# Will this change to a Trainium2 kernel pass its check?

The kernel runs 3 model parts in a row (vith, stable3, phimoe) on the 8 cores of one Trainium2 chip. It is written with Tile and Bass and kept as a source tree under src/, which a build step joins into one file. The check builds it, runs it in the instruction-level simulator with the race detector on, and compares the outputs with a reference. The source before the change passes.

## The change

~~~diff
--- a/src/common/exchange.py
+++ b/src/common/exchange.py
@@ -1,14 +1,16 @@
 from src.common.ctx import CORES
 class Exchange:
     def __init__(self, k):
-        self.k, self.tc = k, k.tc
-    def _run(self, out, in_, stream, **form):
-        with self.tc.collective(replica_groups=[CORES], shared_outs=[out], sems=1, stream=stream) as cc:
-            (recv,) = cc.sems
-            inc = cc.remote_dma_broadcast_einops(out, in_, remote_sem=recv, **form)
-            cc.wait_inc(recv, inc, acquire=[out])
-    def gather(self, out, in_, pattern, stream=None):
-        self._run(out, in_, stream, repeat=pattern)
-    def scatter(self, out, in_, pattern, stream=None, sizes=None):
-        self._run(out, in_, stream, rearrange=pattern, sizes=sizes)
+        self.k, self.n = k, 0
+    def _run(self, out, in_, out_tile, in_tile, **form):
+        tc, nc = self.k.tc, self.k.nc
+        first, self.n = self.n == 0, self.n + 1
+        got, sent = tc.alloc_semaphore(f"got{self.n}"), tc.alloc_semaphore(f"sent{self.n}")
+        extra = {"bir_kernel_barrier": [CORES]} if first else {}
+        with tc.tile_critical(name=f"exchange{self.n}", done={(got, 16): [out_tile], (sent, nc.gpsimd.remote_dma_broadcast_local_sem_inc): [in_tile]}):
+            nc.gpsimd.remote_dma_broadcast_einops(out, in_, remote_sem=got, local_sem=sent, **extra, **form)
+    def gather(self, out, in_, pattern, out_tile, in_tile):
+        self._run(out, in_, out_tile, in_tile, repeat=pattern)
+    def scatter(self, out, in_, pattern, out_tile, in_tile, sizes=None):
+        self._run(out, in_, out_tile, in_tile, rearrange=pattern, sizes=sizes)
 
--- a/src/phimoe/finish.py
+++ b/src/phimoe/finish.py
@@ -3,12 +3,12 @@
 def run(k):
     nc = k.nc
     parts = k.sb("p.parts", [128, 8, 2, c.OWN])
-    k.exchange.scatter(parts[:].rearrange("p r j f -> p r (j f)"), k["p.part"][:].rearrange("p s j f -> p s (j f)"), "R p S f -> S p R f", stream="p.part")
+    k.exchange.scatter(parts[:].rearrange("p r j f -> p r (j f)"), k["p.part"][:].rearrange("p s j f -> p s (j f)"), "R p S f -> S p R f", parts, k["p.part"])
     ps = k.ps("mid", [128, 2, c.OWN])
     for r in range(8):
         nc.tensor.matmul(ps[:], lhsT=k.consts.eye[:], rhs=parts[:, r], start=r == 0, stop=r == 7)
     y = k.sb("p.y", [128, 2, c.OWN])
     nc.vector.tensor_tensor(y[:], ps[:], k["s.y"][:, 0:2, 0 : c.OWN], op=ALU.add)
-    k.exchange.gather(k["y2"], y[:], "R p j c -> S (j p) (R c)", stream="y2")
-    nc.sync.dma_start(out=k.outs[2][:, :], in_=k["y2"])
+    k.exchange.gather(k["y2"][:, :], y[:], "R p j c -> S (j p) (R c)", k["y2"][:, :], y)
+    nc.sync.dma_start(out=k.outs[2][:, :], in_=k["y2"][:, :])
 
--- a/src/phimoe/norm_in.py
+++ b/src/phimoe/norm_in.py
@@ -8,7 +8,7 @@
     for j in range(2):
         nc.vector.bn_stats(st[:, j, :], y[:, j, 0 : c.OWN])
     sts = k.sb("p.sts", [128, 8, 2, 6], F32)
-    k.exchange.gather(sts[:].rearrange("p r j s -> p r (j s)"), st[:].rearrange("p j s -> p (j s)"), "R p f -> S p R f", stream="p.st")
+    k.exchange.gather(sts[:].rearrange("p r j s -> p r (j s)"), st[:].rearrange("p j s -> p (j s)"), "R p f -> S p R f", sts, st)
     mv, rstd, xn = k.sb("p.mv", [128, 2, 2], F32), k.sb("p.rstd", [128, 2], F32), k.sb("p.xn", [128, 2, c.OWN])
     for j in range(2):
         nc.vector.bn_aggr(mv[:, j, :], sts[:, :, j, :])
@@ -19,5 +19,5 @@
     for i, op in enumerate((ALU.mult, ALU.add)):
         nc.vector.tensor_tensor(xn[:], xn[:], cols[:, i, :].unsqueeze(1).to_broadcast([128, 2, c.OWN]), op=op)
     h = k.sb("p.h", [128, 8, 2, c.OWN])
-    k.exchange.gather(h[:].rearrange("p r j f -> p r (j f)"), xn[:].rearrange("p j f -> p (j f)"), "R p f -> S p R f", stream="p.h")
+    k.exchange.gather(h[:].rearrange("p r j f -> p r (j f)"), xn[:].rearrange("p j f -> p (j f)"), "R p f -> S p R f", h, xn)
 
--- a/src/schedule.py
+++ b/src/schedule.py
@@ -31,10 +31,10 @@
     v_load.weights(k)
     v_qkv.begin(k)
     v_fold.projections(k)
-    y0 = k.nc.dram_tensor("y0_all", [3, 256, vc.D], k["dtype"])
-    y1 = k.nc.dram_tensor("y1_all", [2, 256, 2560], k["dtype"])
-    k.t["y0"], k.t["y1"] = [y0[b] for b in range(3)], [y1[b] for b in range(2)]
-    k.t["y2"] = k.nc.dram_tensor("y2_all", [256, 2048], k["dtype"])[:, :]
+    rows = lambda name, width: k.nc.dram_tensor(name, [256, width], k["dtype"])
+    k.t["y0"] = [rows(f"y0_{b}", vc.D) for b in range(3)]
+    k.t["y1"] = [rows(f"y1_{i}", (2048, 512)[i % 2]) for i in range(4)]
+    k.t["y2"] = rows("y2", 2048)
     for t in range(6):
         v_qkv.run(k, t)
     v_load.vectors(k)
@@ -61,7 +61,7 @@
             s_ln.own(k, b - 1)
     for b in vc.ORDER:
         v_finish.rows(k, b)
-        k.nc.sync.dma_start(out=k.outs[0][b * 256 : (b + 1) * 256, :], in_=k["y0"][b])
+        k.nc.sync.dma_start(out=k.outs[0][b * 256 : (b + 1) * 256, :], in_=k["y0"][b][:, :])
     for b in range(2):
         s_load.residual(k, b)
     p_load.gate_up(k)
--- a/src/stable3/attn.py
+++ b/src/stable3/attn.py
@@ -17,7 +17,7 @@
     own = k.sb("s.mown", [128, 3, 256])
     nc.vector.tensor_copy(own[:], tr[:])
     mt = k.sb("s.mt", [128, 8, 3, 256])
-    k.exchange.gather(mt[:].rearrange("p r m t -> p r (m t)"), own[:].rearrange("p m t -> p (m t)"), "R p f -> S p R f", stream="s.mt")
+    k.exchange.gather(mt[:].rearrange("p r m t -> p r (m t)"), own[:].rearrange("p m t -> p (m t)"), "R p f -> S p R f", mt, own)
     nc.vector.tensor_copy(mt[64:128, 0:8:2, 2, :], mt[64:128, 1:8:2, 2, :])
     k.t[f"s.mt{b}"] = mt
 
--- a/src/stable3/ln.py
+++ b/src/stable3/ln.py
@@ -4,7 +4,7 @@
     n = k.sb("s.own", [128, c.CHUNKS, 32])
     norm.columns(k, "s.ln", n[:], k[f"v.y{b + 1}"][:], c.EPS, c.HALF)
     xn = k.sb("s.xn", [128, 8, c.CHUNKS, 32])
-    k.exchange.gather(xn[:].rearrange("p r m t -> p r (m t)"), n[:].rearrange("p m t -> p (m t)"), "R p f -> S p R f", stream="s.xn")
+    k.exchange.gather(xn[:].rearrange("p r m t -> p r (m t)"), n[:].rearrange("p m t -> p (m t)"), "R p f -> S p R f", xn, n)
     k.t[f"s.xn{b}"] = xn
 def joined(k, b):
     h = k.sb("s.h", [128, c.CHUNKS, 8, 32])
--- a/src/stable3/load.py
+++ b/src/stable3/load.py
@@ -33,7 +33,7 @@
         k.sb("s.res", [128, 4, c.OWN])
     res, nc = k["s.res"], k.nc
     pid = nc.sync.partition_id()
-    y0 = k["y0"][b + 1].rearrange("(j p) n -> p j n", p=128)
+    y0 = k["y0"][b + 1][:, :].rearrange("(j p) n -> p j n", p=128)
     nc.sync.dma_start(out=res[:, 2 * b : 2 * b + 2, 0 : c.MAIN], in_=y0[:, :, bass.ds((pid % 5) * c.MAIN, c.MAIN)])
     nc.sync.dma_start(out=res[:, 2 * b : 2 * b + 2, c.MAIN :], in_=y0[:, :, bass.ds(pid * c.REST + (8 * c.MAIN - c.HALF), c.REST)])
 
--- a/src/stable3/out.py
+++ b/src/stable3/out.py
@@ -11,8 +11,10 @@
             r, m = divmod(i, 2) if i < 16 else (2 * (i - 16), 2)
             nc.tensor.matmul(ps[:], lhsT=mt[:, r, m, j * 128 : (j + 1) * 128], rhs=w[:, i, :], start=i == 0, stop=i == c.KO - 1)
         nc.vector.tensor_tensor(y[:, 2 * b + j, :], ps[:], k["s.res"][:, 2 * b + j, :], op=ALU.add)
-    blk = k["y1"][b]
-    k.exchange.gather(blk[:, 0:2048], y[:, 2 * b : 2 * b + 2, 0 : c.MAIN], "R p j c -> S (j p) (R c)", stream="y1")
-    k.exchange.gather(blk[:, 2048:], y[:, 2 * b : 2 * b + 2, c.MAIN :], "R p j c -> S (j p) (R c)", stream="y1")
-    nc.sync.dma_start(out=k.outs[1][b * 256 : (b + 1) * 256, :], in_=blk)
+    main, rest = k["y1"][2 * b], k["y1"][2 * b + 1]
+    k.exchange.gather(main[:, :], y[:, 2 * b : 2 * b + 2, 0 : c.MAIN], "R p j c -> S (j p) (R c)", main[:, :], y)
+    k.exchange.gather(rest[:, :], y[:, 2 * b : 2 * b + 2, c.MAIN :], "R p j c -> S (j p) (R c)", rest[:, :], y)
+    rows = slice(b * 256, (b + 1) * 256)
+    nc.sync.dma_start(out=k.outs[1][rows, 0:2048], in_=main[:, :])
+    nc.sync.dma_start(out=k.outs[1][rows, 2048:], in_=rest[:, :])
 
--- a/src/vith/attn.py
+++ b/src/vith/attn.py
@@ -7,6 +7,6 @@
     out = k.sb("v.mix", [128, 2, c.HEADS, c.E])
     attention.mix(k, c.ATTN, b, p, k["v.rows"][:, :, 2], out)
     got = k.sb("v.mixr", [32, 8, c.WIDTH])
-    k.exchange.scatter(got[:], out[:].rearrange("p j h e -> p j (h e)"), "R (S a) j f -> S (j a) R f", stream="v.mix", sizes={"a": 16})
+    k.exchange.scatter(got[:], out[:].rearrange("p j h e -> p j (h e)"), "R (S a) j f -> S (j a) R f", got, out, sizes={"a": 16})
     k.t[f"v.mixr{b}"] = got
 
--- a/src/vith/finish.py
+++ b/src/vith/finish.py
@@ -17,5 +17,5 @@
         nc.tensor.transpose(tr[:, m, :], y16[:, m, :], k.consts.eye[:])
     out = k.sb("v.yrows", [32, c.D])
     nc.scalar.copy(out[:], tr[:].rearrange("t m p -> t (m p)"))
-    k.exchange.gather(k["y0"][b], out[:], "R t f -> S (R t) f", stream="y0")
+    k.exchange.gather(k["y0"][b][:, :], out[:], "R t f -> S (R t) f", k["y0"][b][:, :], out)
 
--- a/src/vith/mlp.py
+++ b/src/vith/mlp.py
@@ -22,6 +22,6 @@
                 nc.tensor.matmul(ps[:, i, :], lhsT=w[:, t, m + i, :], rhs=hid[:, t, :], start=t == 0, stop=t == c.HT - 1)
         (nc.scalar.copy if m % 4 else nc.vector.tensor_copy)(part[:, :, m : m + 2, :].rearrange("p r m t -> p m r t"), ps[:].rearrange("p m (r t) -> p m r t", r=8))
     parts = k.sb("v.parts", [128, 8, c.CHUNKS, 32])
-    k.exchange.scatter(parts[:].rearrange("p r m t -> p r (m t)"), part[:].rearrange("p s m t -> p s (m t)"), "R p S f -> S p R f", stream="v.part")
+    k.exchange.scatter(parts[:].rearrange("p r m t -> p r (m t)"), part[:].rearrange("p s m t -> p s (m t)"), "R p S f -> S p R f", parts, part)
     k.t[f"v.parts{b}"] = parts
 
--- a/src/vith/out.py
+++ b/src/vith/out.py
@@ -19,7 +19,7 @@
     own = k.sb("v.h2own", [128, c.CHUNKS, 32])
     norm.columns(k, "v.lm", own[:], x2[:], c.EPS, c.D)
     h2 = k.sb("v.h2", [128, 8, c.CHUNKS, 32])
-    k.exchange.gather(h2[:].rearrange("p r m t -> p r (m t)"), own[:].rearrange("p m t -> p (m t)"), "R p f -> S p R f", stream="v.h2")
+    k.exchange.gather(h2[:].rearrange("p r m t -> p r (m t)"), own[:].rearrange("p m t -> p (m t)"), "R p f -> S p R f", h2, own)
     k.t[f"v.h2{b}"] = h2
     x2b = k.sb("v.x2b", [128, c.CHUNKS, 32], F32)
     nc.gpsimd.tensor_tensor(x2b[:], x2[:], k["v.cols"][:, 1, :].unsqueeze(2).to_broadcast([128, c.CHUNKS, 32]), op=ALU.add)
~~~

## Review

The diff replaces tc.collective in src/common/exchange.py by tile_critical with a raw broadcast and new semaphores per exchange. Which calls of exchange, which tiles and which other users of semaphores or gpsimd remote transfers does src hold?

~~~text
$ grep -rnE 'exchange|semaphore|tile_critical|collective|remote_dma|k\.sb\(|def sb|barrier' src
src/main.py:5:from src.common.exchange import Exchange
src/main.py:27:        k.consts, k.exchange, k.stream = Consts(k), Exchange(k), Stream(k)
src/stable3/attn.py:7:    out = k.sb("s.mix", [128, 2, c.HEADS, c.E])
src/stable3/attn.py:17:    own = k.sb("s.mown", [128, 3, 256])
src/stable3/attn.py:19:    mt = k.sb("s.mt", [128, 8, 3, 256])
src/stable3/attn.py:20:    k.exchange.gather(mt[:].rearrange("p r m t -> p r (m t)"), own[:].rearrange("p m t -> p (m t)"), "R p f -> S p R f", stream="s.mt")
src/stable3/fold.py:4:    k.sb("s.w_eff", [128, c.CHUNKS, 2, 480])
src/stable3/fold.py:8:    top = k.sb("s.gain", [128, 3, c.WIDTH], F32)
src/stable3/fold.py:23:    nc.scalar.copy(k.sb("s.bias", [128, 2, 480], F32)[:], ps[:, :, 0:480])
src/stable3/ln.py:4:    n = k.sb("s.own", [128, c.CHUNKS, 32])
src/stable3/ln.py:6:    xn = k.sb("s.xn", [128, 8, c.CHUNKS, 32])
src/stable3/ln.py:7:    k.exchange.gather(xn[:].rearrange("p r m t -> p r (m t)"), n[:].rearrange("p m t -> p (m t)"), "R p f -> S p R f", stream="s.xn")
src/stable3/ln.py:10:    h = k.sb("s.h", [128, c.CHUNKS, 8, 32])
src/stable3/load.py:6:    raw = k.sb("s.cols16", [128, 4, c.CHUNKS])
src/stable3/load.py:10:    nc.gpsimd.tensor_copy(k.sb("s.cols", [128, 2, c.CHUNKS], F32)[:], raw[:, 0:2, :])
src/stable3/load.py:11:    raw = k.sb("s.cs16", [128, 2, 4, c.ROT])
src/stable3/load.py:14:    cs = k.sb("s.cs", [128, 2, 4, 2, c.ROT], F32)
src/stable3/load.py:33:        k.sb("s.res", [128, 4, c.OWN])
src/stable3/qkv.py:6:    attention.prepare(k, k.sb("s.qk", [97, 2 * c.HEADS, c.TOKENS]), k.sb("s.val", [128, 4, c.HEADS, attention.V]), c.HEADS)
src/stable3/qkv.py:11:    a = k.sb("s.rot", [128, 3, 2, c.HEADS, 2 * n], F32)
src/stable3/qkv.py:31:        rows = k.sb("s.rows", [128, 2, c.HEADS, c.E])
src/stable3/out.py:6:        k.sb("s.y", [128, 4, c.OWN])
src/stable3/out.py:15:    k.exchange.gather(blk[:, 0:2048], y[:, 2 * b : 2 * b + 2, 0 : c.MAIN], "R p j c -> S (j p) (R c)", stream="y1")
src/stable3/out.py:16:    k.exchange.gather(blk[:, 2048:], y[:, 2 * b : 2 * b + 2, c.MAIN :], "R p j c -> S (j p) (R c)", stream="y1")
src/schedule.py:77:    k.sb("p.part", [128, 8, 2, 256])
src/common/norm.py:5:    v, t = k.sb(f"{tag}.v", list(out.shape), F32), k.sb(f"{tag}.t", list(out.shape), F32)
src/common/norm.py:17:    st = k.sb(f"{tag}.st", [n, groups, 6], F32)
src/common/norm.py:21:    mv = k.sb(f"{tag}.mv", [n, 2], F32)
src/common/norm.py:23:    rstd = k.sb(f"{tag}.rstd", [n, 1], F32)
src/common/norm.py:31:    both = k.sb(f"{tag}.both", [128, 2, n], F32)
src/common/norm.py:32:    sq = k.sb(f"{tag}.sq", [128, m, n], F32)
src/common/norm.py:38:    mean = k.sb(f"{tag}.mean", [128, 2, n], F32)
src/common/norm.py:40:    var = k.sb(f"{tag}.var", [128, n], F32)
src/common/norm.py:44:    rstd = k.sb(f"{tag}.rstd", [128, n], F32)
src/common/ctx.py:12:        self.arena = self.consts = self.stream = self.exchange = None
src/common/ctx.py:19:    def sb(self, name, shape, dtype=BF):
src/common/arena.py:43:    def sb(self, name, shape, dtype=BF):
src/common/stream.py:6:        t = k.sb(name, shape) if dtype is None else k.sb(name, shape, dtype)
src/common/consts.py:6:        wide = k.sb("c.wide", [128, 128], F32)
src/common/consts.py:8:        self.eye32 = k.sb("c.eye32", [128, 128], F32)
(107 lines in all)
~~~

The printed lines show tiles coming from k.sb, a def sb at src/common/arena.py:43, and some tiles of the diff, such as s.mt and s.xn; the rest is cut off past 40 of 107 lines. How does arena.py place tiles, and how is an old tenant of the bytes freed and ordered against the new one?

~~~text
$ cat -n src/common/arena.py | sed -n '1,75p'
1	from concourse import mybir
2	from src.common.ctx import BF
3	CAPACITY = 212800
4	BANK = 2048
5	def fit(when, bufs, key):
6	    placed, out = [], {}
7	    for name, size, first, last, copies in sorted(bufs, key=lambda b: (key(b), b[0])):
8	        size = -(-size // 32) * 32 * copies
9	        a, b = when[first], when[last]
10	        assert a <= b, name
11	        at = 0
12	        for lo, hi in sorted((o, o + s) for o, s, x, y in placed if x <= b and a <= y):
13	            if at + size <= lo:
14	                break
15	            at = max(at, hi)
16	        placed.append((at, size, a, b))
17	        out[name] = at
18	    return out, max(o + s for o, s, _, _ in placed)
19	def solve(stages, bufs):
20	    when = {s: i for i, s in enumerate(stages)}
21	    span = lambda b: when[b[3]] - when[b[2]] + 1
22	    size = lambda b: b[1] * b[4]
23	    keys = (lambda b: -size(b), lambda b: (-span(b), -size(b)), lambda b: -span(b) * size(b), lambda b: (span(b) < len(stages) - 1, -size(b)))
24	    out, top = min((fit(when, bufs, key) for key in keys), key=lambda f: f[1])
25	    most = max((sum(-(-b[1] // 32) * 32 * b[4] for b in bufs if when[b[2]] <= i <= when[b[3]]), s) for s, i in when.items())
26	    assert top <= CAPACITY, f"the plan needs {top} bytes of {CAPACITY}; the fullest stage holds {most}"
27	    return out
28	class Arena:
29	    def __init__(self, tc, stages, bufs, banks):
30	        names = [b[0] for b in bufs]
31	        assert len(set(names)) == len(names), "a buffer is planned twice"
32	        self.spec = {b[0]: b for b in bufs}
33	        self.offset = solve(stages, bufs)
34	        self.banks = banks
35	        self.sb_cm = tc.tile_pool(name="arena", bufs=1)
36	        self.ps_cm = tc.psum_pool(name="banks", bufs=1)
37	    def __enter__(self):
38	        self.sbuf, self.psum = self.sb_cm.__enter__(), self.ps_cm.__enter__()
39	        return self
40	    def __exit__(self, *exc):
41	        self.ps_cm.__exit__(*exc)
42	        self.sb_cm.__exit__(*exc)
43	    def sb(self, name, shape, dtype=BF):
44	        _, size, _, _, copies = self.spec[name]
45	        need = mybir.dt.size(dtype)
46	        for n in shape[1:]:
47	            need *= n
48	        assert need <= size, f"{name}: {need} bytes, planned {size}"
49	        return self.sbuf.tile(shape, dtype, name=name, tag=name, bufs=copies, offset=self.offset[name])
50	    def ps(self, tag, shape, dtype):
51	        first, copies, banks = self.banks[tag]
52	        pad = [shape[0], banks * BANK // mybir.dt.size(dtype)]
53	        return self.psum.tile(shape, dtype, name=tag, tag=tag, bufs=copies, offset=first * BANK, padded_shape=pad if len(shape) == 2 else None)
~~~

Arena tiles get a fixed offset, and planned lifetimes by stage let disjoint tiles share bytes (src/common/arena.py:12-16, 49); release within a core is left to the Tile pool. Since a raw broadcast writes other cores, what did tc.collective in the diff guard, and where are its code and tile_critical?

~~~text
$ grep -rnE 'def (collective|tile_critical|alloc_semaphore|wait_inc|remote_dma_broadcast)|bir_kernel_barrier|remote_dma_broadcast_local_sem_inc|shared_outs' lib/concourse
(library or docs, not printed)
~~~

The grep in lib/concourse pointed to tile.py:647, a text on the local increment of a broadcast, and to bass.py:811 and integration.py:7088. From tile.py around line 647: what does a tile_critical with done order locally, and what does it say of a write by another core into a tile?

~~~text
$ cat -n lib/concourse/tile.py | sed -n '605,684p'
(library or docs, not printed)
~~~

How does the broadcast use local_sem, remote_sem and the kernel barrier, and does it wait for anything of the peers beyond that barrier?

~~~text
$ cat -n lib/concourse/bass.py | sed -n '800,860p'
(library or docs, not printed)
~~~

The two reads showed that a collective issues a ready signal on the Pool queue; the broadcast wrapper passes its arguments, an optional kernel barrier among them, to the Rust side. Hazards: a remote write over bytes a peer still uses, got and sent counts, Pool order. The diff edits src/schedule.py: in which order do exchanges and stages run?

~~~text
$ cat -n src/schedule.py | sed -n '18,96p'
18	from src.vith import load as v_load
19	from src.vith import mlp as v_mlp
20	from src.vith import out as v_out
21	from src.vith import qkv as v_qkv
22	STAGES = ["start", "v.ln", "v.qkv", "v.attn", "v.out", "v.mlp", "s.attn", "s.out", "p.up", "p.down", "end"]
23	def run(k):
24	    v_load.first_vectors(k)
25	    for t in range(2):
26	        v_load.tile(k, t)
27	    v_load.projections(k)
28	    for t in range(2, 6):
29	        v_load.tile(k, t)
30	    v_load.own_tokens(k)
31	    v_load.weights(k)
32	    v_qkv.begin(k)
33	    v_fold.projections(k)
34	    y0 = k.nc.dram_tensor("y0_all", [3, 256, vc.D], k["dtype"])
35	    y1 = k.nc.dram_tensor("y1_all", [2, 256, 2560], k["dtype"])
36	    k.t["y0"], k.t["y1"] = [y0[b] for b in range(3)], [y1[b] for b in range(2)]
37	    k.t["y2"] = k.nc.dram_tensor("y2_all", [256, 2048], k["dtype"])[:, :]
38	    for t in range(6):
39	        v_qkv.run(k, t)
40	    v_load.vectors(k)
41	    s_load.vectors(k)
42	    p_load.vectors(k)
43	    p_select.prepare(k)
44	    v_fold.up(k)
45	    v_ln.residual(k)
46	    s_load.weights(k)
47	    s_fold.begin(k)
48	    s_fold.bias(k)
49	    for m in range(10):
50	        s_fold.chunk(k, m)
51	    for b in vc.ORDER:
52	        v_attn.run(k, b)
53	    for b in vc.ORDER:
54	        v_out.run(k, b)
55	    s_load.out_weights(k)
56	    for b in vc.ORDER:
57	        v_mlp.up(k, b)
58	        v_mlp.down(k, b)
59	        v_finish.total(k, b)
60	        if b:
61	            s_ln.own(k, b - 1)
62	    for b in vc.ORDER:
63	        v_finish.rows(k, b)
64	        k.nc.sync.dma_start(out=k.outs[0][b * 256 : (b + 1) * 256, :], in_=k["y0"][b])
65	    for b in range(2):
66	        s_load.residual(k, b)
67	    p_load.gate_up(k)
68	    s_qkv.begin(k)
69	    for b in range(2):
70	        s_qkv.run(k, b)
71	        s_attn.run(k, b)
72	    p_load.down(k)
73	    for b in range(2):
74	        s_out.run(k, b)
75	        if b == 0:
76	            p_norm.run(k)
77	    k.sb("p.part", [128, 8, 2, 256])
78	    with k.tc.If(p_select.crowded(k)) as crowded:
79	        p_dense.run(k)
80	    with crowded.Else():
81	        p_sparse.run(k)
82	    p_finish.run(k)
~~~

src/schedule.py:73-82 runs p_norm between the two blocks of s_out, then the rest of phimoe with an If at line 78 ahead of p_finish. Stages like those at line 22 enter the overlap test of arena.py:12. What sizes, stages and copies are planned for the destinations of the exchanges (v.mixr, v.h2, v.parts, s.xn, s.mt, p.sts, p.h, p.parts)?

~~~text
$ grep -rnE '"(v\.mixr|v\.h2|v\.parts|s\.xn|s\.mt|p\.sts|p\.h|p\.parts|p\.xn|v\.part|p\.part|s\.mown|s\.own|v\.h2own|v\.mix|v\.yrows)",.*"(v|s|p|start|end)|"(got|up|down|end|start)"' src
src/main.py:12:CONST_BUFS = [("c.wide", 512, "start", "end", 1), ("c.eye32", 512, "start", "end", 1), ("c.eye", 256, "start", "end", 1), ("c.hide", 512, "start", "end", 1), ("c.zero", 256, "start", "end", 1), ("c.ones", 256, "start", "end", 1),
src/main.py:13:              ("c.upper", 256, "start", "end", 1), ("c.ones_sq", 256, "start", "end", 1), ("c.count", 512, "start", "end", 1)]
src/stable3/plan.py:9:    ("s.cols16", 4 * CH * 2, "start", "v.mlp", 1),
src/stable3/plan.py:10:    ("s.cols", 2 * CH * 4, "start", "v.mlp", 1),
src/stable3/plan.py:11:    ("s.cs16", 2 * 4 * c.ROT * 2, "start", "s.attn", 1),
src/stable3/plan.py:12:    ("s.cs", 2 * 4 * 2 * c.ROT * 4, "start", "s.attn", 1),
src/stable3/plan.py:20:    ("s.own", CH * 32 * 2, "v.mlp", "s.attn", 2),
src/stable3/plan.py:21:    ("s.xn", 8 * CH * 32 * 2, "v.mlp", "s.attn", 2),
src/stable3/plan.py:31:    ("s.mown", 3 * 256 * 2, "s.attn", "s.attn", 2),
src/stable3/plan.py:32:    ("s.mt", 8 * 3 * 256 * 2, "s.attn", "s.out", 2),
src/schedule.py:22:STAGES = ["start", "v.ln", "v.qkv", "v.attn", "v.out", "v.mlp", "s.attn", "s.out", "p.up", "p.down", "end"]
src/vith/plan.py:4:    ("v.w_qkv", 3 * CH * c.WIDTH * 2, "start", "v.qkv", 1),
src/vith/plan.py:5:    ("v.w_o", CH * c.D * 2, "start", "v.out", 1),
src/vith/plan.py:6:    ("v.w_up", CH * c.HT * 128 * 2, "start", "v.mlp", 1),
src/vith/plan.py:7:    ("v.w_down", c.HT * c.D * 2, "start", "v.mlp", 1),
src/vith/plan.py:8:    ("v.w_fold", 3 * CH * c.WIDTH * 2, "start", "v.qkv", 1),
src/vith/plan.py:9:    ("v.b_row", 3 * c.WIDTH * 2, "start", "v.qkv", 1),
src/vith/plan.py:10:    ("v.bias", 3 * c.WIDTH * 4, "start", "v.qkv", 1),
src/vith/plan.py:11:    ("v.cols16", 6 * CH * 2, "start", "v.mlp", 1),
src/vith/plan.py:12:    ("v.cols", 2 * CH * 4, "start", "v.mlp", 1),
src/vith/plan.py:13:    ("v.bup16", c.HT * 2, "start", "v.mlp", 1),
src/vith/plan.py:14:    ("v.bup", c.HT * 4, "start", "v.mlp", 1),
src/vith/plan.py:15:    ("v.x", c.D * 2, "start", "v.attn", 1),
src/vith/plan.py:16:    ("v.xt", c.D * 2, "start", "v.qkv", 6),
src/vith/plan.py:17:    ("v.xn", c.D * 2, "start", "v.qkv", 3),
src/vith/plan.py:18:    ("v.ln.st", 4 * 6 * 4, "start", "v.qkv", 2),
src/vith/plan.py:19:    ("v.ln.mv", 8, "start", "v.qkv", 2),
src/vith/plan.py:20:    ("v.ln.rstd", 4, "start", "v.qkv", 2),
src/vith/plan.py:21:    ("v.xb", CH * 96 * 4, "start", "v.out", 1),
src/vith/plan.py:22:    ("v.h1", CH * 128 * 2, "start", "v.qkv", 3),
src/vith/plan.py:23:    ("v.rows", 6 * 6 * 96 * 2, "start", "v.attn", 1),
src/vith/plan.py:24:    ("v.qk", 4 * T * 2, "start", "v.attn", 1),
src/vith/plan.py:28:    ("v.mix", 2 * c.WIDTH * 2, "v.attn", "v.out", 3),
src/vith/plan.py:29:    ("v.mixr", 8 * c.WIDTH * 2, "v.attn", "v.out", 3),
src/vith/plan.py:40:    ("v.h2own", CH * 32 * 2, "v.attn", "v.out", 3),
src/vith/plan.py:41:    ("v.h2", 8 * CH * 32 * 2, "v.attn", "v.mlp", 3),
src/vith/plan.py:43:    ("v.part", 8 * CH * 32 * 2, "v.mlp", "v.mlp", 2),
src/vith/plan.py:44:    ("v.parts", 8 * CH * 32 * 2, "v.mlp", "v.mlp", 2),
src/vith/plan.py:46:    ("v.yrows", c.D * 2, "v.mlp", "v.mlp", 2),
src/phimoe/plan.py:6:    ("p.cols", 2 * c.OWN * 2, "start", "p.up", 1),
(56 lines in all)
~~~

src/phimoe/norm_in.py and finish.py in the diff take tiles sts, h and parts in one folder, and Arena takes buffers with stages (arena.py:29-33). In src/phimoe/plan.py, what lifetimes and sizes are given to the phimoe tiles?

~~~text
$ cat -n src/phimoe/plan.py | sed -n '1,50p'
1	from src.phimoe import config as c
2	BUFS = [
3	    ("p.w_gate", c.CHUNKS * 2 * c.F * 2, "s.attn", "p.up", 1),
4	    ("p.w_up", c.CHUNKS * 2 * c.F * 2, "s.attn", "p.up", 1),
5	    ("p.w_down", c.KD * c.D * 2, "s.out", "p.up", 1),
6	    ("p.cols", 2 * c.OWN * 2, "start", "p.up", 1),
7	    ("p.gates16", 4 * 2, "start", "p.up", 1),
8	    ("p.gates", 4 * 4, "start", "p.up", 1),
9	    ("p.st", 12 * 4, "s.out", "p.up", 1),
10	    ("p.sts", 8 * 12 * 4, "s.out", "p.up", 1),
11	    ("p.mv", 4 * 4, "s.out", "p.up", 1),
12	    ("p.rstd", 2 * 4, "s.out", "p.up", 1),
13	    ("p.xn", 2 * c.OWN * 2, "s.out", "p.up", 1),
14	    ("p.ln.v", 2 * 4, "s.out", "p.up", 1),
15	    ("p.ln.t", 2 * 4, "s.out", "p.up", 1),
16	    ("p.mask", 4 * 4, "start", "p.up", 1),
17	    ("p.mask16", 4 * 2, "start", "p.up", 1),
18	    ("p.pos", 6 * 4, "start", "p.up", 1),
19	    ("p.most", 4, "start", "p.up", 1),
20	    ("p.count", 4, "start", "p.up", 1),
21	    ("p.take", 2 * 128 * 2, "start", "p.up", 1),
22	    ("p.give16", 2 * 128 * 2, "start", "p.up", 1),
23	    ("p.give", 2 * 128 * 2, "start", "p.up", 1),
24	    ("p.h", 16 * c.TOKENS * 2, "s.out", "p.up", 1),
25	    ("p.picked", c.CHUNKS * 128 * 2, "p.up", "p.up", 1),
26	    ("p.silu", 512 * 4, "p.up", "p.up", 1),
27	    ("p.hidden", 512 * 2, "p.up", "p.up", 1),
28	    ("p.rows", c.D * 2, "p.up", "p.up", 1),
29	    ("p.turned", c.CHUNKS * 128 * 2, "p.up", "p.up", 1),
30	    ("p.silud", c.F * 4, "p.up", "p.up", 2),
31	    ("p.hid", 2 * c.F * 2, "p.up", "p.up", 2),
32	    ("p.hidt", c.KD * 128 * 2, "p.up", "p.up", 2),
33	    ("p.part", 2 * c.D * 2, "p.up", "p.down", 1),
34	    ("p.parts", 8 * 2 * c.OWN * 2, "p.down", "p.down", 1),
35	    ("p.y", 2 * c.OWN * 2, "p.down", "p.down", 1),
36	]
~~~

plan.py:34 plans p.parts for p.down alone while lines 3-32 end at p.up, so arena.py:12 lets them share bytes; v.parts has 2 copies for three blocks. The earlier grep in lib/concourse pointed to tile_rust.pyi:849: does tile_critical with done wait for peers?

~~~text
$ cat -n lib/concourse/tile_rust.pyi | sed -n '846,925p'
(library or docs, not printed)
~~~

From the phimoe plan, the tiles w_gate, w_up, w_down, picked, hidden and rows end at p.up, and schedule.py:81 calls p_sparse.run before p_finish. Which engines read and write them there, up to the write of p.part?

~~~text
$ cat -n src/phimoe/sparse.py | sed -n '1,60p'
1	from src.common.ctx import ACT, ALU, F32
2	from src.phimoe import config as c
3	from src.phimoe.select import N
4	AT = (0, 1, 2, 3, 5, 6, 7)
5	def picked(k):
6	    nc = k.nc
7	    h, take = k["p.h"], k["p.take"]
8	    out = k.sb("p.picked", [128, c.CHUNKS, N])
9	    for q in range(0, c.CHUNKS, 4):
10	        ps = k.ps("mid", [128, 4, N])
11	        for i in range(4):
12	            r, m = divmod(q + i, 2)
13	            for j in range(2):
14	                nc.tensor.matmul(ps[:, i, :], lhsT=h[:, r, j, m * 128 : (m + 1) * 128], rhs=take[:, j, :], start=j == 0, stop=j == 1)
15	        (nc.scalar.copy if q % 8 else nc.vector.tensor_copy)(out[:, q : q + 4, :], ps[:])
16	    return out
17	def hidden(k, x):
18	    nc = k.nc
19	    flat = lambda w: w[:].rearrange("p m x f -> p m (x f)")
20	    both = [k.ps("mid", [128, 8, c.SLOTS]) for _ in range(2)]
21	    for ps, w in zip(both, (flat(k["p.w_gate"]), flat(k["p.w_up"]))):
22	        for q, at in enumerate(AT):
23	            lo, hi = (0, 2) if q == 3 else (q // 4, q // 4 + 1)
24	            for m in range(c.CHUNKS):
25	                nc.tensor.matmul(ps[:, at : at + hi - lo, :], lhsT=w[:, m, q * 128 : (q + 1) * 128], rhs=x[:, m, lo * c.SLOTS : hi * c.SLOTS], start=m == 0, stop=m == c.CHUNKS - 1)
26	    silu = k.sb("p.silu", [128, 8, c.SLOTS], F32)
27	    nc.scalar.activation(silu[:], both[0][:], ACT.Silu)
28	    hid = k.sb("p.hidden", [128, 8, c.SLOTS])
29	    nc.vector.tensor_tensor(hid[:], both[1][:], silu[:], op=ALU.mult)
30	    return hid
31	def down(k, hid):
32	    nc = k.nc
33	    w = k["p.w_down"]
34	    out = k.sb("p.rows", [128, c.D])
35	    steps = [[(hid[:, q], w[:, q]) for q in range(3)] + [(hid[0:64, 3], w[0:64, 3])], [(hid[64:128, 4], w[64:128, 3])] + [(hid[:, q + 1], w[:, q]) for q in range(4, 7)]]
36	    for q in range(0, c.D, 1024):
37	        ps = k.ps("wide", [128, 2, 512])
38	        for i in range(2):
39	            cols = slice(q + 512 * i, q + 512 * i + 512)
40	            for s in range(4):
41	                for x in range(2):
42	                    lhs, rhs = steps[x][s]
43	                    nc.tensor.matmul(ps[64 * x : 64 * x + 64, i, :], lhsT=lhs, rhs=rhs[:, cols], start=s == 0, stop=s == 3)
44	            (nc.scalar.copy if i else nc.vector.tensor_copy)(out[:, cols], ps[:, i, :])
45	    return out
46	def spread(k, rows):
47	    nc = k.nc
48	    part, give = k["p.part"], k["p.give"]
49	    for j in range(2):
50	        for q in range(4):
51	            ps = k.ps("mid", [128, 2, c.OWN])
52	            nc.tensor.matmul(ps[:].rearrange("p s f -> p (s f)"), lhsT=give[:, j, :], rhs=rows[:, q * 512 : (q + 1) * 512], start=True, stop=True)
53	            (nc.scalar.copy if q % 2 else nc.vector.tensor_copy)(part[:, 2 * q : 2 * q + 2, j, :], ps[:])
54	def run(k):
55	    spread(k, down(k, hidden(k, picked(k))))
~~~

The stub at tile_rust.pyi:849 gives only a signature, so peer waits stay unshown; sparse.py:14-53 reads p.h, p.w_gate, p.w_up, p.w_down, p.give on the tensor engine and writes p.rows and p.part on scalar and vector. What do docs say of done, the kernel barrier and peers in a tile_critical that sends?

~~~text
$ grep -rnE 'done=|bir_kernel_barrier|tile_critical.*(send|remote|peer|done)|(peer|other core).*(ready|overwrit|slot|tile)' docs
(library or docs, not printed)
~~~

From plan.py:3-34 the offsets depend on constants and on the buffers live in p.down, which arena.py:12 keeps apart from p.parts. Which constants set these sizes, and which buffers reach p.down or end?

~~~text
$ grep -rnE '^(from|import)? ?.*(\b(TOKENS|OWN|CHUNKS|KD|F|D|KO|SLOTS|ORDER|MAIN|REST)\b.* = |"p\.down"|"end", [0-9]|"p\.up", [0-9]|"s\.out", [0-9])' src
src/main.py:12:CONST_BUFS = [("c.wide", 512, "start", "end", 1), ("c.eye32", 512, "start", "end", 1), ("c.eye", 256, "start", "end", 1), ("c.hide", 512, "start", "end", 1), ("c.zero", 256, "start", "end", 1), ("c.ones", 256, "start", "end", 1),
src/main.py:13:              ("c.upper", 256, "start", "end", 1), ("c.ones_sq", 256, "start", "end", 1), ("c.count", 512, "start", "end", 1)]
src/stable3/config.py:2:TOKENS, D, HALF, E = 512, 2560, 1280, 80
src/stable3/config.py:6:CHUNKS = HALF // 128
src/stable3/config.py:8:MAIN, REST = 256, 64
src/stable3/config.py:9:OWN = MAIN + REST
src/stable3/config.py:10:KO = D // 128
src/stable3/plan.py:5:    ("s.w_o", c.KO * c.OWN * 2, "v.mlp", "s.out", 1),
src/stable3/plan.py:32:    ("s.mt", 8 * 3 * 256 * 2, "s.attn", "s.out", 2),
src/stable3/plan.py:33:    ("s.res", 4 * c.OWN * 2, "s.attn", "s.out", 1),
src/stable3/plan.py:34:    ("s.y", 4 * c.OWN * 2, "s.out", "p.down", 1),
src/schedule.py:22:STAGES = ["start", "v.ln", "v.qkv", "v.attn", "v.out", "v.mlp", "s.attn", "s.out", "p.up", "p.down", "end"]
src/vith/config.py:2:TOKENS, D, E, HID = 768, 1280, 80, 5120
src/vith/config.py:3:BLOCKS, OWN = 3, 32
src/vith/config.py:6:CHUNKS = D // 128
src/vith/config.py:10:ORDER = (1, 2, 0)
src/phimoe/config.py:1:TOKENS, D, F = 256, 2048, 448
src/phimoe/config.py:3:CHUNKS = D // 128
src/phimoe/config.py:4:OWN = D // 8
src/phimoe/config.py:5:KD = EXPERTS * F // 128
src/phimoe/config.py:7:SLOTS = 64
src/phimoe/plan.py:3:    ("p.w_gate", c.CHUNKS * 2 * c.F * 2, "s.attn", "p.up", 1),
src/phimoe/plan.py:4:    ("p.w_up", c.CHUNKS * 2 * c.F * 2, "s.attn", "p.up", 1),
src/phimoe/plan.py:5:    ("p.w_down", c.KD * c.D * 2, "s.out", "p.up", 1),
src/phimoe/plan.py:6:    ("p.cols", 2 * c.OWN * 2, "start", "p.up", 1),
src/phimoe/plan.py:7:    ("p.gates16", 4 * 2, "start", "p.up", 1),
src/phimoe/plan.py:8:    ("p.gates", 4 * 4, "start", "p.up", 1),
src/phimoe/plan.py:9:    ("p.st", 12 * 4, "s.out", "p.up", 1),
src/phimoe/plan.py:10:    ("p.sts", 8 * 12 * 4, "s.out", "p.up", 1),
src/phimoe/plan.py:11:    ("p.mv", 4 * 4, "s.out", "p.up", 1),
src/phimoe/plan.py:12:    ("p.rstd", 2 * 4, "s.out", "p.up", 1),
src/phimoe/plan.py:13:    ("p.xn", 2 * c.OWN * 2, "s.out", "p.up", 1),
src/phimoe/plan.py:14:    ("p.ln.v", 2 * 4, "s.out", "p.up", 1),
src/phimoe/plan.py:15:    ("p.ln.t", 2 * 4, "s.out", "p.up", 1),
src/phimoe/plan.py:16:    ("p.mask", 4 * 4, "start", "p.up", 1),
src/phimoe/plan.py:17:    ("p.mask16", 4 * 2, "start", "p.up", 1),
src/phimoe/plan.py:18:    ("p.pos", 6 * 4, "start", "p.up", 1),
src/phimoe/plan.py:19:    ("p.most", 4, "start", "p.up", 1),
src/phimoe/plan.py:20:    ("p.count", 4, "start", "p.up", 1),
src/phimoe/plan.py:21:    ("p.take", 2 * 128 * 2, "start", "p.up", 1),
(54 lines in all)
~~~

The docs grep pointed to collectives.md:380, which orders a remote DMA into a peer after a handshake whose group holds the peer, since the peer may not have entered the kernel yet, and to 02-tile.md:118-160, on done. The last grep gave F 448, D 2048 and ORDER (1, 2, 0); p.parts' exact offset was not shown. Remaining question: does the missing handshake come out as a data race?

## Verdict

1. exchange.py drops tc.collective for a raw broadcast in tile_critical(done=...); only the first exchange names bir_kernel_barrier.
2. Before, each exchange was a collective, which issues a ready signal (lib/concourse/tile.py:605-628). Now the sender waits for its own tiles; no wait for a peer's readers appears in the lines read.
3. v.parts fires likely: src/vith/plan.py:44 plans 2 copies, ORDER (1, 2, 0) makes 3 blocks, so block 0 likely takes block 1's slot. A sender's local total of block 1 does not prove that peers finished reading it. Whether the s.xn gathers between (schedule.py:60-61) gate the third send was not traced: open.
4. p.parts is planned for p.down (plan.py:34); p.w_gate, p.w_up, p.w_down, p.h and p.rows end at p.up, so arena.py:12 lets them share bytes. A fast core may send while a peer still runs sparse.py:14-53. The exact offset was not derived: open, likely shared.
5. Counts: each exchange has its own got and sent, so different increments meeting one wait is unlikely; the 16 of got was not checked in Rust: open.
6. Pool order, the place of the first barrier after scheduling, and rebase around the If at schedule.py:78: open, weighed lower.
7. The heaviest risk is the unordered remote write over a peer's reads: data race.

Forecast: data race.

## The check

~~~text
tile_stack_vith_stable3_phimoe.py: 35 modules, 1062 lines
E   concourse.bass_interp.WorkerRaceCondition: Worker process crashed during simulation: 1 (exit code 1), 2 (exit code 1), 3 (exit code 1), 4 (exit code 1), 5 (exit code 1), 6 (exit code 1), 7 (exit code 1), 8 (exit code 1)
E   Worker 1 raised bass_rust.RaceCondition: Multi-core race on p.parts_3210: prior op issued by core 0, current op issued by core 3 (detected on core 0)
E   WRITE(p.parts_3210) without proper synchronization with prior op READ(p.w_gate_1988) which is core 0 PE instruction #3002, but this WRITE is only synchronized with core 0 PE instructions through #2937.
E   Prior Instruction I-5540 :  PE Ldweights wait:S[DMAHW4_88]>=80 in=[dt.bfloat16@p.w_gate_1988_set:[[14336, 128], [1, 128]]] tile_size=(128, 128) tile_position=(0, 0)  layer=timed_kernel
E   Current Instruction I-3213 :  PL RemoteDMABroadcastHostgenTriggerAnt wait:S[Activation_88]>=119 out=[dt.bfloat16@p.parts_3210_set:[[4096, 128], [1, 4096]]] in=[dt.bfloat16@p.part_2576_set:[[4096, 128], [1, 4096]]] contiguous_bytes=1024 remote_sem=145 remote_sem_name=got23 local_sem_update=SyncUpdate(sync_type='semaphore', id=146, ant_name='sent23', update_mode='sem-add-imm', update_value=16, update_reg=None) src_stride_d=1024 src_stride_i=262144 src_stride_j=0 dst_stride_s=1024 dst_stride_i=262144 dst_stride_j=0 dim_i=128 dim_j=1 dst_shared=False cce=0 cce_dtype=0 replica_group_size=8 port_peer_only=False  layer=timed_kernel
E   Prior READ AP: PhysicalAccessPattern(ap=[[14336, 128], [1, 128]], offset=0, dtype=dt.bfloat16, dynamic_ap_info=None, memref='p.w_gate_1988', memsetref='p.w_gate_1988_set', shape_register=None, bass_ap=None)
E   Current WRITE AP: PhysicalAccessPattern(ap=[[4096, 128], [1, 512]], offset=1536, dtype=dt.bfloat16, dynamic_ap_info=None, memref='p.parts_3210', memsetref='p.parts_3210_set', shape_register=None, bass_ap=None)
E   Shadow view of prior READ:1128
E   Shadow view of current WRITE:2226
E   Prior Instruction Traceback:
E     File "test_sim_stack_vith_stable3_phimoe.py", line 1161, in test_tile_stack_vith_stable3_phimoe
E       _rtest()
E     File "test_sim_stack_vith_stable3_phimoe.py", line 867, in test_tile_stack_vith_stable3_phimoe
E       _ret = tile_stack_vith_stable3_phimoe_kernel(tc, ins, outs)
E     File "src/main.py:28, in tile_stack_vith_stable3_phimoe_kernel
E       schedule__run(k)
E     File "src/schedule.py:81, in schedule__run
E       phimoe_sparse__run(k)
E     File "src/phimoe/sparse.py:55, in phimoe_sparse__run
E       phimoe_sparse__spread(k, phimoe_sparse__down(k, phimoe_sparse__hidden(k, phimoe_sparse__picked(k))))
E     File "src/phimoe/sparse.py:25, in phimoe_sparse__hidden
E       nc.tensor.matmul(ps[:, at : at + hi - lo, :], lhsT=w[:, m, q * 128 : (q + 1) * 128], rhs=x[:, m, lo * phimoe_config__SLOTS : hi * phimoe_config__SLOTS], start=m == 0, stop=m == phimoe_config__CHUNKS - 1)
E   Current Instruction Traceback:
E     File "test_sim_stack_vith_stable3_phimoe.py", line 1161, in test_tile_stack_vith_stable3_phimoe
E       _rtest()
E     File "test_sim_stack_vith_stable3_phimoe.py", line 867, in test_tile_stack_vith_stable3_phimoe
E       _ret = tile_stack_vith_stable3_phimoe_kernel(tc, ins, outs)
E     File "src/main.py:28, in tile_stack_vith_stable3_phimoe_kernel
E       schedule__run(k)
E     File "src/schedule.py:82, in schedule__run
E       phimoe_finish__run(k)
E     File "src/phimoe/finish.py:6, in phimoe_finish__run
E       k.exchange.scatter(parts[:].rearrange("p r j f -> p r (j f)"), k["p.part"][:].rearrange("p s j f -> p s (j f)"), "R p S f -> S p R f", parts, k["p.part"])
E     File "src/common/exchange.py:15, in scatter
E       self._run(out, in_, out_tile, in_tile, rearrange=pattern, sizes=sizes)
E     File "src/common/exchange.py:11, in _run
E       nc.gpsimd.remote_dma_broadcast_einops(out, in_, remote_sem=got, local_sem=sent, **extra, **form)
E     File "concourse/bass.py", line 830, in remote_dma_broadcast_einops
E   (The other workers' errors are in this exception's `raised`, and on stderr.)
1 failed
~~~

## Finding the cause

The run answered that a data race fires: the p.parts send of core 3 meets core 0's read of p.w_gate at sparse.py:25, through the shared bytes suspected in step 4. Widening the plan of p.parts would part them. Which stable3 tiles end at s.attn or s.out, and with what sizes?

~~~text
$ cat -n src/stable3/plan.py | sed -n '1,40p'
1	from src.stable3 import config as c
2	CH = c.CHUNKS
3	BUFS = [
4	    ("s.w_qkv", 3 * 2 * CH * c.WIDTH * 2, "v.attn", "v.mlp", 1),
5	    ("s.w_o", c.KO * c.OWN * 2, "v.mlp", "s.out", 1),
6	    ("s.w_eff", CH * 2 * 480 * 2, "v.attn", "s.attn", 1),
7	    ("s.bias", 2 * 480 * 4, "v.attn", "s.attn", 1),
8	    ("s.gain", 3 * c.WIDTH * 4, "v.attn", "v.mlp", 2),
9	    ("s.cols16", 4 * CH * 2, "start", "v.mlp", 1),
10	    ("s.cols", 2 * CH * 4, "start", "v.mlp", 1),
11	    ("s.cs16", 2 * 4 * c.ROT * 2, "start", "s.attn", 1),
12	    ("s.cs", 2 * 4 * 2 * c.ROT * 4, "start", "s.attn", 1),
13	    ("s.ln.both", 2 * 32 * 4, "v.mlp", "s.attn", 2),
14	    ("s.ln.sq", CH * 32 * 4, "v.mlp", "s.attn", 2),
15	    ("s.ln.mean", 2 * 32 * 4, "v.mlp", "s.attn", 2),
16	    ("s.ln.var", 32 * 4, "v.mlp", "s.attn", 2),
17	    ("s.ln.rstd", 32 * 4, "v.mlp", "s.attn", 2),
18	    ("s.ln.v", 32 * 4, "v.mlp", "s.attn", 2),
19	    ("s.ln.t", 32 * 4, "v.mlp", "s.attn", 2),
20	    ("s.own", CH * 32 * 2, "v.mlp", "s.attn", 2),
21	    ("s.xn", 8 * CH * 32 * 2, "v.mlp", "s.attn", 2),
22	    ("s.h", CH * 256 * 2, "s.attn", "s.attn", 2),
23	    ("s.rot", 3 * 2 * 4 * 20 * 4, "s.attn", "s.attn", 2),
24	    ("s.rows", 2 * c.WIDTH * 2, "s.attn", "s.attn", 2),
25	    ("s.qk", 2 * c.HEADS * c.TOKENS * 2, "s.attn", "s.attn", 1),
26	    ("s.val", 4 * c.HEADS * 96 * 2, "s.attn", "s.attn", 1),
27	    ("s.nm", 2 * c.HEADS * 2, "s.attn", "s.attn", 2),
28	    ("s.p", c.HEADS * 4 * 256 * 2, "s.attn", "s.attn", 2),
29	    ("s.rec", 4 * 4, "s.attn", "s.attn", 2),
30	    ("s.mix", 2 * c.WIDTH * 2, "s.attn", "s.attn", 2),
31	    ("s.mown", 3 * 256 * 2, "s.attn", "s.attn", 2),
32	    ("s.mt", 8 * 3 * 256 * 2, "s.attn", "s.out", 2),
33	    ("s.res", 4 * c.OWN * 2, "s.attn", "s.out", 1),
34	    ("s.y", 4 * c.OWN * 2, "s.out", "p.down", 1),
35	]
~~~

The message places the send at finish.py:6 and the last earlier all-core exchange in phimoe is the p.h gather of the diff's norm_in.py. Which tiles and reads must a core finish before it sends xn?

~~~text
$ cat -n src/phimoe/norm_in.py | sed -n '1,30p'
1	from src.common import norm
2	from src.common.ctx import ALU, F32
3	from src.phimoe import config as c
4	def run(k):
5	    nc = k.nc
6	    y = k["s.y"]
7	    st = k.sb("p.st", [128, 2, 6], F32)
8	    for j in range(2):
9	        nc.vector.bn_stats(st[:, j, :], y[:, j, 0 : c.OWN])
10	    sts = k.sb("p.sts", [128, 8, 2, 6], F32)
11	    k.exchange.gather(sts[:].rearrange("p r j s -> p r (j s)"), st[:].rearrange("p j s -> p (j s)"), "R p f -> S p R f", sts, st)
12	    mv, rstd, xn = k.sb("p.mv", [128, 2, 2], F32), k.sb("p.rstd", [128, 2], F32), k.sb("p.xn", [128, 2, c.OWN])
13	    for j in range(2):
14	        nc.vector.bn_aggr(mv[:, j, :], sts[:, :, j, :])
15	    norm.inverse_root(k, "p.ln", rstd[:], mv[:, :, 1], c.EPS)
16	    for j in range(2):
17	        nc.vector.tensor_scalar(xn[:, j, :], y[:, j, 0 : c.OWN], mv[:, j, 0:1], rstd[:, j : j + 1], op0=ALU.subtract, op1=ALU.mult)
18	    cols = k["p.cols"]
19	    for i, op in enumerate((ALU.mult, ALU.add)):
20	        nc.vector.tensor_tensor(xn[:], xn[:], cols[:, i, :].unsqueeze(1).to_broadcast([128, 2, c.OWN]), op=op)
21	    h = k.sb("p.h", [128, 8, 2, c.OWN])
22	    k.exchange.gather(h[:].rearrange("p r j f -> p r (j f)"), xn[:].rearrange("p j f -> p (j f)"), "R p f -> S p R f", h, xn)
~~~

In the diff stable3/out.py makes s.y of block 0, which schedule.py:73-76 places ahead of p_norm and block 1 after it. Which tiles does block 1 still read after the xn send?

~~~text
$ cat -n src/stable3/out.py | sed -n '1,20p'
1	from src.common.ctx import ALU
2	from src.stable3 import config as c
3	def run(k, b):
4	    nc = k.nc
5	    if b == 0:
6	        k.sb("s.y", [128, 4, c.OWN])
7	    y, mt, w = k["s.y"], k[f"s.mt{b}"], k["s.w_o"]
8	    for j in range(2):
9	        ps = k.ps("mid", [128, c.OWN])
10	        for i in range(c.KO):
11	            r, m = divmod(i, 2) if i < 16 else (2 * (i - 16), 2)
12	            nc.tensor.matmul(ps[:], lhsT=mt[:, r, m, j * 128 : (j + 1) * 128], rhs=w[:, i, :], start=i == 0, stop=i == c.KO - 1)
13	        nc.vector.tensor_tensor(y[:, 2 * b + j, :], ps[:], k["s.res"][:, 2 * b + j, :], op=ALU.add)
14	    main, rest = k["y1"][2 * b], k["y1"][2 * b + 1]
15	    k.exchange.gather(main[:, :], y[:, 2 * b : 2 * b + 2, 0 : c.MAIN], "R p j c -> S (j p) (R c)", main[:, :], y)
16	    k.exchange.gather(rest[:, :], y[:, 2 * b : 2 * b + 2, c.MAIN :], "R p j c -> S (j p) (R c)", rest[:, :], y)
17	    rows = slice(b * 256, (b + 1) * 256)
18	    nc.sync.dma_start(out=k.outs[1][rows, 0:2048], in_=main[:, :])
19	    nc.sync.dma_start(out=k.outs[1][rows, 2048:], in_=rest[:, :])
~~~

The vith plan also feeds arena.py:24, and the earlier grep showed only parts of it. Which vith sizes and stages complete the sums for a longer p.parts?

~~~text
$ cat -n src/vith/plan.py | sed -n '1,55p'
1	from src.vith import config as c
2	T, CH = c.TOKENS, c.CHUNKS
3	BUFS = [
4	    ("v.w_qkv", 3 * CH * c.WIDTH * 2, "start", "v.qkv", 1),
5	    ("v.w_o", CH * c.D * 2, "start", "v.out", 1),
6	    ("v.w_up", CH * c.HT * 128 * 2, "start", "v.mlp", 1),
7	    ("v.w_down", c.HT * c.D * 2, "start", "v.mlp", 1),
8	    ("v.w_fold", 3 * CH * c.WIDTH * 2, "start", "v.qkv", 1),
9	    ("v.b_row", 3 * c.WIDTH * 2, "start", "v.qkv", 1),
10	    ("v.bias", 3 * c.WIDTH * 4, "start", "v.qkv", 1),
11	    ("v.cols16", 6 * CH * 2, "start", "v.mlp", 1),
12	    ("v.cols", 2 * CH * 4, "start", "v.mlp", 1),
13	    ("v.bup16", c.HT * 2, "start", "v.mlp", 1),
14	    ("v.bup", c.HT * 4, "start", "v.mlp", 1),
15	    ("v.x", c.D * 2, "start", "v.attn", 1),
16	    ("v.xt", c.D * 2, "start", "v.qkv", 6),
17	    ("v.xn", c.D * 2, "start", "v.qkv", 3),
18	    ("v.ln.st", 4 * 6 * 4, "start", "v.qkv", 2),
19	    ("v.ln.mv", 8, "start", "v.qkv", 2),
20	    ("v.ln.rstd", 4, "start", "v.qkv", 2),
21	    ("v.xb", CH * 96 * 4, "start", "v.out", 1),
22	    ("v.h1", CH * 128 * 2, "start", "v.qkv", 3),
23	    ("v.rows", 6 * 6 * 96 * 2, "start", "v.attn", 1),
24	    ("v.qk", 4 * T * 2, "start", "v.attn", 1),
25	    ("v.nm", 2 * 2 * 2, "v.attn", "v.attn", 2),
26	    ("v.p", 2 * 6 * 256 * 2, "v.attn", "v.attn", 2),
27	    ("v.rec", 4 * 4, "v.attn", "v.attn", 2),
28	    ("v.mix", 2 * c.WIDTH * 2, "v.attn", "v.out", 3),
29	    ("v.mixr", 8 * c.WIDTH * 2, "v.attn", "v.out", 3),
30	    ("v.mixt", CH * 32 * 2, "v.attn", "v.out", 3),
31	    ("v.x2", CH * 32 * 4, "v.attn", "v.mlp", 3),
32	    ("v.x2b", CH * 32 * 4, "v.attn", "v.mlp", 3),
33	    ("v.lm.both", 2 * 32 * 4, "v.attn", "v.out", 2),
34	    ("v.lm.sq", CH * 32 * 4, "v.attn", "v.out", 2),
35	    ("v.lm.mean", 2 * 32 * 4, "v.attn", "v.out", 2),
36	    ("v.lm.var", 32 * 4, "v.attn", "v.out", 2),
37	    ("v.lm.rstd", 32 * 4, "v.attn", "v.out", 2),
38	    ("v.lm.v", 32 * 4, "v.attn", "v.out", 2),
39	    ("v.lm.t", 32 * 4, "v.attn", "v.out", 2),
40	    ("v.h2own", CH * 32 * 2, "v.attn", "v.out", 3),
41	    ("v.h2", 8 * CH * 32 * 2, "v.attn", "v.mlp", 3),
42	    ("v.hid", c.HT * 256 * 2, "v.mlp", "v.mlp", 2),
43	    ("v.part", 8 * CH * 32 * 2, "v.mlp", "v.mlp", 2),
44	    ("v.parts", 8 * CH * 32 * 2, "v.mlp", "v.mlp", 2),
45	    ("v.y16", CH * 32 * 2, "v.mlp", "s.attn", 3),
46	    ("v.yrows", c.D * 2, "v.mlp", "v.mlp", 2),
47	]
~~~

The reads showed that norm_in.py:22 sends xn only after the block 0 result of s.y, while block 1 of stable3/out.py, later in program order, reads s.mt and s.w_o, and those end at s.out. Can p.parts keep off all bytes live from s.out on, within arena.py's capacity?

The detector names the p.parts write by core 3 (src/phimoe/finish.py:6, through exchange.py:11) against core 0's PE read of p.w_gate (sparse.py:25). plan.py:34 gives p.parts the stage p.down alone and plan.py:3 ends p.w_gate at p.up, so arena.py:12 lets both take the same bytes. The broadcast in exchange.py:11 replaced the ready signal of tc.collective and waits for the sender's own part, not for peers' matmuls; the last exchange whose arrival the expert work needs is the p.h gather (norm_in.py:22), which every core sends before those matmuls. Planning p.parts from s.out keeps it apart from every tile planned into s.out, p.up or p.down, including the s.mt and s.w_o that block 1 reads.

~~~diff
--- a/src/phimoe/plan.py
+++ b/src/phimoe/plan.py
@@ -31,7 +31,7 @@
     ("p.hid", 2 * c.F * 2, "p.up", "p.up", 2),
     ("p.hidt", c.KD * 128 * 2, "p.up", "p.up", 2),
     ("p.part", 2 * c.D * 2, "p.up", "p.down", 1),
-    ("p.parts", 8 * 2 * c.OWN * 2, "p.down", "p.down", 1),
+    ("p.parts", 8 * 2 * c.OWN * 2, "s.out", "p.down", 1),
     ("p.y", 2 * c.OWN * 2, "p.down", "p.down", 1),
 ]
 
~~~

The race on p.parts likely disappears and the kernel likely passes, since 8192 bytes should fit beside the tiles of s.out and p.up. The remaining risk is that other offsets move, for instance that of p.sts, so a race there could show next.

~~~text
tile_stack_vith_stable3_phimoe.py: 35 modules, 1062 lines
Relative error of output 0 in the simulator: 3.468e-03
Relative error of output 1 in the simulator: 4.858e-03
Relative error of output 2 in the simulator: 5.961e-03
1 passed
~~~

## Why

The changed kernel fails in the scatter of src/phimoe/finish.py. src/phimoe/plan.py planned p.parts for p.down alone and p.w_gate up to p.up, so src/common/arena.py could give both the same bytes. src/common/exchange.py now sends by a raw broadcast, without the tc.collective that listed the destination in shared_outs. The run reported a RaceCondition: core 3's write of p.parts, on got23, was not ordered after core 0's PE read of p.w_gate at src/phimoe/sparse.py:25. With p.parts planned from s.out the check passed; the runs do not isolate how much of that longer lifetime was needed. In these runs, p.parts planned for p.down alone held under tc.collective and failed under the raw broadcast, which held once p.parts was planned from s.out.

Read before the verdict: src/common/arena.py:1-75, lib/concourse/tile.py:605-684, lib/concourse/bass.py:800-860, src/schedule.py:18-96, src/phimoe/plan.py:1-50, lib/concourse/tile_rust.pyi:846-925, src/phimoe/sparse.py:1-60.
